# Will this change to a Trainium2 kernel pass its check?

The kernel runs 3 model parts in a row (gpt2xl, stablelm, starcoder3) on the 8 cores of one Trainium2 chip. It is written with Tile and Bass and kept as a source tree under src/, which a build step joins into one file. The check builds it, runs it in the instruction-level simulator with the race detector on, and compares the outputs with a reference. The source before the change passes.

## The change

~~~diff
--- a/src/common/norm.py
+++ b/src/common/norm.py
@@ -28,11 +28,13 @@
     s.last(m.pool, mv, m.minus_half)
     return root, mark
 def centred(m, s, line, out, src, mv, *ready):
+    if line is m.pool:
+        line.settle()
     line.wait(*ready)
     if line is m.act:
         inst = m.nc.scalar.activation(out, src, ACT.Identity, bias=mv[:, 3:4], scale=mv[:, 2:3])
     else:
-        inst = m.nc.vector.tensor_scalar(out, src, mv[:, 0:1], mv[:, 2:3], ALU.subtract, ALU.mult)
+        inst = line.e.tensor_scalar(out, src, mv[:, 0:1], mv[:, 2:3], ALU.subtract, ALU.mult)
     mark = line.tick(inst)
     s.last(line, out, src, mv)
     return mark
--- a/src/gpt2xl/front.py
+++ b/src/gpt2xl/front.py
@@ -31,7 +31,7 @@
             b = int(step[1:] or 0)
             if step[0] == "S":
                 scaled[b] = norm1.statistics(m, s, b, x[b], centred.get(b - 2))
-                if b == 5:
+                if b == 6:
                     pads.attention(m, s)
                     pads.head24(m, s)
                     pads.later(m, s)
@@ -39,7 +39,7 @@
                 g_a = g_a or consts.turned(m, s, m.stage1, m.cols1, 0, 26, m.bank[4])
                 centred[b] = norm1.centre(m, s, b, scaled[b], xhat_free.get(b - 3))
                 if b == 5:
-                    loads.out(m, s, centred[5])
+                    loads.out(m, s, centred[4], centred[5])
                     loads.mlp(m, s)
             elif step == "T6":
                 turned[b] = head24.turn(m, s, centred[b], m.xhat[0][0:96, :], m.bank[0:2], g_a)
--- a/src/gpt2xl/norm1.py
+++ b/src/gpt2xl/norm1.py
@@ -8,7 +8,8 @@
     return norm.scales(m, s, mv, c.EPS, norm.stats(m, s, x, c.CHUNKS, st, mv, (loaded, mv_free)), bias=False)[0]
 def centre(m, s, b, scaled, xhat_free):
     x, _, mv, xhat = tiles(m, b)
-    return norm.centred(m, s, m.dve, xhat, x, mv, scaled, xhat_free)
+    line = m.pool if b in (1, 3, 5) else m.dve
+    return norm.centred(m, s, line, xhat, x, mv, scaled, xhat_free)
 def columns(m, gain, bias):
     return [lambda k, r, at=at: m.cols1[0:r, at + k:at + k + 1] for at in (gain, bias)]
 def turn(m, s, b, mark, cols):
--- a/src/schedule.py
+++ b/src/schedule.py
@@ -92,6 +92,7 @@
     with section(m, "finish_b") as s:
         finish.run(m, s, (2, 3, 4, 5), m.bank[0:4], c1.CHUNKS)
     exchanges.send_y0(m, x, 1)
+def stablelm_rest(m):
     with section(m, "hidden_b") as s:
         names = ((m.w3[:, :, 0:384], "w_q"), (m.w3[:, :, 384:416], "w_k"), (m.w3[:, :, 416:448], "w_v"))
         weights(m, s, [(t, "starcoder3_" + name) for t, name in names])
@@ -117,6 +118,7 @@
             down2.short_chunks(m, s, n, m.bank[4 + 2 * n:6 + 2 * n])
     down2.scatter(m, x, 1)
 def starcoder3(m, x):
+    stablelm_rest(m)
     stablelm_down(m, x)
     with section(m, "project3") as s:
         warm.keep(m, s, m.bank[7], 8)
--- a/src/starcoder3/plan.py
+++ b/src/starcoder3/plan.py
@@ -20,9 +20,9 @@
     m.mixc = p("mixc", "D", 18432, [128, 24, 24])
     m.h3T = [p(f"h3T{i}", "G", 8192 + 768 * i, [128, n, 24]) for i, n in enumerate((16, 8))]
     m.q3 = p("q3", "B", 0, [24, 448], F32)
-    m.q72 = p("q72", "B", 1792, [72, 128], F32)
-    m.kn = p("kn", "B", 2304, [3, 256], F32)
-    m.vn = p("vn", "B", 3328, [3, 256], F32)
+    m.q72 = p("q72", "H", 0, [72, 128], F32)
+    m.kn = p("kn", "H", 512, [3, 256], F32)
+    m.vn = p("vn", "H", 1536, [3, 256], F32)
     m.vnb = p("vnb", "B", 4352, [3, 256])
     m.turn = [p(f"turn{i}", "B", 4864 + 512 * i, [72, 128], F32) for i in range(2)]
     m.turn += [p(f"turn{i}", "D", i * 1024, [3, 256], F32) for i in (2, 3)]
@@ -39,7 +39,7 @@
     m.pnew = p("pnew", "G", 1600, [3, 72])
     m.mixT3 = p("mixT3", "G", 1792, [128, 72])
     m.rs = p("rs", "G", 1984, [128, 72], F32)
-    m.mixall = p("mixall", "G", 2304, [128, 8, 72])
+    m.mixall = p("mixall", "H", 2560, [128, 8, 72])
     m.b3w = p("b3w", "F", 17792, [24, 448])
     m.gained3 = p("gained3", "D", 4096, [128, c.KT, 24], F32)
     m.mv3 = p("mv3", "K", 2272, [24, 4], F32)
~~~

## Review

The diff moves three centring steps to the pool engine, shifts front.py steps, splits a schedule function and moves starcoder3 tiles into region H. This read of src/schedule.py asks in what order the sections run and which function holds each one.

~~~text
$ cat -n src/schedule.py | sed -n '1,80p'
1	from concourse import mybir
2	from src.common import consts, exchange, warm
3	from src.common.lines import section
4	from src.common.stream import tiled
5	from src.gpt2xl import attention, down, exchanges, finish, front, head24, loads, norm2, pads, project, up, vectors
6	from src.gpt2xl import config as c1
7	from src.stablelm import config as c2
8	from src.stablelm import down as down2
9	from src.stablelm import enter as enter2
10	from src.stablelm import hidden as hidden2
11	from src.starcoder3 import constants as constants3
12	from src.starcoder3 import enter as enter3
13	from src.starcoder3 import keys as keys3
14	from src.starcoder3 import output as output3
15	from src.starcoder3 import project as project3
16	from src.starcoder3 import rotary as rotary3
17	from src.starcoder3 import scores as scores3
18	from src.starcoder3 import values as values3
19	def weights(m, s, names, *after):
20	    for dst, name in names:
21	        m.stream.load(s, dst, tiled(dst, m.ins[name]), *after)
22	def prologue(m):
23	    front.start(m)
24	    vectors.first(m)
25	    consts.make(m)
26	    scratch = m.mixT.rearrange("p k t -> p (k t)")
27	    consts.pick(m, scratch[:, 0:128].rearrange("p (r a) -> p r a", r=8))
28	    constants3.pick8(m, scratch[0:64, 128:192].rearrange("p (r a) -> p r a", r=8))
29	    constants3.make(m)
30	    pads.first(m)
31	def gpt2xl_attention(m, x):
32	    head24.gather(m, x)
33	    state = ({}, {}, {})
34	    attention.run_a(m, state)
35	    exchanges.scatter_mix(m, x, 0)
36	    with section(m, "own") as s:
37	        project.residual(m, s)
38	        constants3.signed_sine(m, s)
39	    attention.run_b(m, state)
40	    exchanges.scatter_mix(m, x, 1)
41	    with section(m, "b_down") as s:
42	        loads.bias_down(m, s)
43	    with section(m, "head24") as s:
44	        head24.attend(m, s, m.bank[0:5])
45	def gpt2xl_middle(m, x):
46	    with section(m, "project") as s:
47	        mixT = project.turned(m, s, m.bank[0:2])
48	        keys3.load(m, s, m.Kn, "k_past", m.pe.mark())
49	        pads.repeated(m, s)
50	        mark = project.multiply(m, s, mixT, m.bank[2:6])
51	        norm2.run(m, s, mark, m.bank[6:8] + m.bank[0:2])
52	    exchanges.gather_h2(m, x)
53	    with section(m, "keys") as s:
54	        norm2.with_bias(m, s)
55	        keys3.turn(m, s, m.bank[2:6])
56	def gpt2xl_up(m):
57	    def loads_of_the_next(mark):
58	        weights(m, s, [(m.wd2, "stablelm_w_down")], mark)
59	        keys3.load(m, s, m.V3, "v_past")
60	        hidden2.weights(m, s)
61	    with section(m, "up0") as s:
62	        up.run(m, s, 0, m.bank[0:4], loads_of_the_next)
63	    with section(m, "up1") as s:
64	        up.run(m, s, 1, m.bank[0:4])
65	def block(m, x, b, banks, before=None):
66	    with section(m, f"down{b}") as s:
67	        if before:
68	            before(s)
69	        down.run(m, s, b, banks)
70	    exchanges.scatter_part(m, x, b)
71	def gpt2xl_down(m, x):
72	    low, high = m.bank[0:4], m.bank[4:8]
73	    for b in range(3):
74	        block(m, x, b, (high, low)[b % 2])
75	    centred = {}
76	    def sums(s):
77	        mark = finish.run(m, s, (0, 1), low, c2.STATS, enter2.statistics(m, s))
78	        centred[0] = enter2.centre(m, s, mark)
79	    block(m, x, 3, low, sums)
80	    with section(m, "turn2") as s:
~~~

The lines gave the order of sections from prologue to the start of gpt2xl_down; the changed function lies further on. This read asks which sections follow line 80 and what the new function stablelm_rest takes over.

~~~text
$ cat -n src/schedule.py | sed -n '80,159p'
80	    with section(m, "turn2") as s:
81	        enter2.turn(m, s, centred[0], m.bank[0])
82	    enter2.gather(m, x)
83	    enter3.gather_residual(m, x)
84	    exchanges.send_y0(m, x, 0)
85	    block(m, x, 4, high)
86	    exchanges.store_y0(m, 0)
87	    block(m, x, 5, low)
88	def stablelm_up(m, x):
89	    with section(m, "hidden_a") as s:
90	        for f in range(3):
91	            hidden2.run(m, s, f, m.bank[4 + 2 * (f % 2):6 + 2 * (f % 2)])
92	    with section(m, "finish_b") as s:
93	        finish.run(m, s, (2, 3, 4, 5), m.bank[0:4], c1.CHUNKS)
94	    exchanges.send_y0(m, x, 1)
95	    with section(m, "hidden_b") as s:
96	        names = ((m.w3[:, :, 0:384], "w_q"), (m.w3[:, :, 384:416], "w_k"), (m.w3[:, :, 416:448], "w_v"))
97	        weights(m, s, [(t, "starcoder3_" + name) for t, name in names])
98	        wide = lambda name: m.ins["starcoder3_" + name][None, :].partition_broadcast(24)
99	        m.stream.load(s, m.b3w, [(m.b3w[:, a:a + n], wide(name)) for a, name, n in ((0, "b_q", 384), (384, "b_k", 32), (416, "b_v", 32))])
100	        m.stream.load(s, m.bo3w, [(m.bo3w, wide("b_o"))])
101	        for f in range(3, c2.FT):
102	            hidden2.run(m, s, f, m.bank[4 + 2 * (f % 2):6 + 2 * (f % 2)])
103	        down2.pad(m, s)
104	def stablelm_down(m, x):
105	    for n in range(4):
106	        with section(m, f"down2_{n}") as s:
107	            if not n:
108	                weights(m, s, [(m.wo3, "starcoder3_w_o")])
109	            down2.chunk(m, s, n, m.bank[n])
110	        if n % 2:
111	            enter3.gather_parts(m, x, n // 2)
112	    down2.scatter(m, x, 0)
113	    with section(m, "down2_4") as s:
114	        m.act.tick(m.nc.scalar.activation(m.warm, m.minus_half, mybir.ActivationFunctionType.Exp))
115	        s.last(m.act, m.warm, m.minus_half)
116	        for n in range(2):
117	            down2.short_chunks(m, s, n, m.bank[4 + 2 * n:6 + 2 * n])
118	    down2.scatter(m, x, 1)
119	def starcoder3(m, x):
120	    stablelm_down(m, x)
121	    with section(m, "project3") as s:
122	        warm.keep(m, s, m.bank[7], 8)
123	        ready = enter3.centre(m, s, enter3.rows(m, s, m.bank[0:4]))
124	        warm.keep(m, s, m.bank[7], 6)
125	        h3 = enter3.turn(m, s, ready, m.bank[0])
126	        warm.keep(m, s, m.bank[7], 5)
127	        project3.run(m, s, h3, m.bank[1])
128	    project3.scatter(m, x)
129	    with section(m, "finish2") as s:
130	        for n in range(2):
131	            down2.finish(m, s, n, m.bank[2 + 2 * n:4 + 2 * n])
132	    down2.send(m, x)
133	    with section(m, "scores3") as s:
134	        past, new = m.bank[1:3], m.bank[3]
135	        turned = rotary3.key(m, s)
136	        views, marks = scores3.past_scores(m, s, rotary3.query(m, s, m.bank[0]), past)
137	        new_mark = scores3.new_scores(m, s, rotary3.key_columns(m, s, m.bank[4], turned), new)
138	        m.sp.wait(new_mark)
139	    exchanges.store_y0(m, 1)
140	    with section(m, "values3") as s:
141	        mark = scores3.minus_max(m, s, views, marks, new_mark, new, past, m.bank[0])
142	        marks = scores3.exponentials(m, s, views, mark, new, past)
143	        values3.run(m, s, marks, m.bank[4], m.bank[5])
144	        warm.keep(m, s, m.bank[7], 12)
145	    values3.gather(m, x)
146	    with section(m, "output3") as s:
147	        m.sp.wait(output3.run(m, s, m.bank[6]))
148	    down2.store(m)
149	    output3.send(m, x)
150	def phase(m, sems, outs, *stages):
151	    with exchange.opened(m, outs, sems) as cc:
152	        x = exchange.Phase(m, cc)
153	        for stage in stages:
154	            stage(m, x)
155	        assert x.used == sems
156	def run(m):
157	    prologue(m)
158	    front.run(m)
159	    with section(m, "vectors") as s:
~~~

The diff makes the pool line run tensor_scalar after line.settle. This read of src/gpt2xl/front.py asks in what order the steps S, C and T run and what the moved pads calls and loads.out used to follow.

~~~text
$ cat -n src/gpt2xl/front.py | sed -n '1,70p'
1	from src.common import consts, warm
2	from src.common.lines import section
3	from src.gpt2xl import config as c
4	from src.gpt2xl import head24, loads, norm1, pads, qkv, vectors
5	ORDER = ("S0 S1 C0 S2 T0 C1 S3 T1 V0 C2 S4 T2 v0 V1 C3 S5 T3 v1 V2 C4 A0 v2 T4 C5 S6 A1 T5 C6 A2 T6 "
6	         "V3 v3 L V4 v4 B0 l V5 v5 B1 B2").split()
7	def start(m):
8	    m.pid = m.nc.sync.partition_id()
9	    with section(m, "start") as s:
10	        for b in range(3):
11	            loads.x(m, s, b, by=m.act)
12	def run(m):
13	    with section(m, "front") as s:
14	        x = [None] * 3
15	        w = {"V": loads.v(m, s)}
16	        x.append(loads.x(m, s, 3))
17	        bv = vectors.of_values(m, s)
18	        x.append(loads.x(m, s, 4))
19	        w["0"] = loads.qk(m, s, 0)
20	        x.append(loads.x(m, s, 5))
21	        stage = vectors.of_heads(m, s)
22	        w["1"], w["2"] = loads.qk(m, s, 1), loads.qk(m, s, 2)
23	        w24, owned, b24 = loads.head24(m, s)
24	        x.append(owned)
25	        tables = head24.load_tables(m, s)
26	        loads.bias_out(m, s)
27	        vectors.rest(m, s)
28	        g_a = None
29	        scaled, centred, turned, xhat_free, leave, used, cols = {}, {}, {}, {}, {}, 0, None
30	        for step in ORDER:
31	            b = int(step[1:] or 0)
32	            if step[0] == "S":
33	                scaled[b] = norm1.statistics(m, s, b, x[b], centred.get(b - 2))
34	                if b == 5:
35	                    pads.attention(m, s)
36	                    pads.head24(m, s)
37	                    pads.later(m, s)
38	            elif step[0] == "C":
39	                g_a = g_a or consts.turned(m, s, m.stage1, m.cols1, 0, 26, m.bank[4])
40	                centred[b] = norm1.centre(m, s, b, scaled[b], xhat_free.get(b - 3))
41	                if b == 5:
42	                    loads.out(m, s, centred[5])
43	                    loads.mlp(m, s)
44	            elif step == "T6":
45	                turned[b] = head24.turn(m, s, centred[b], m.xhat[0][0:96, :], m.bank[0:2], g_a)
46	            elif step[0] == "T":
47	                turned[b], xhat_free[b] = norm1.turn(m, s, b, centred[b], g_a)
48	                if b == 0:
49	                    warm.keep(m, s, m.bank[7], 5)
50	            elif step[0] == "v":
51	                leave[b](bv)
52	            else:
53	                bank, used = m.bank[4 + used % 4], used + 1
54	                if step[0] == "V":
55	                    leave[b] = qkv.values(m, s, b, bank, w["V"], *turned[b])
56	                elif step == "L":
57	                    qkv24 = head24.project(m, s, bank, b24, w24, *turned[6])
58	                elif step == "l":
59	                    head24.split(m, s, bank, qkv24)
60	                else:
61	                    cols = cols or consts.turned(m, s, m.stage1b, m.cols1, 26, 3, bank, stage)
62	                    half = int(step[0] == "B")
63	                    ready = [mark for i in range(3) for mark in turned[3 * half + i]]
64	                    qkv.heads(m, s, b, half, bank, cols, w[step[1]], *ready)
65	        head24.masks(m, s, tables)
~~~

The diff renames regions for q72, kn, vn and mixall in src/starcoder3/plan.py. This read asks which tiles of starcoder3 lie in region H and in region B.

~~~text
$ cat -n src/starcoder3/plan.py | sed -n '1,70p'
1	from src.common.arena import F32
2	from src.starcoder3 import config as c
3	def place(m):
4	    p = m.arena.place
5	    m.KT3 = p("KT3", "A", 24576, [128, c.PAIRS, c.NJ, 128])
6	    m.Kn = p("Kn", "E", 0, [128, c.PAIRS, c.NJ, 128])
7	    m.V3 = p("V3", "E", 0, [128, c.PAIRS, c.NJ, 128])
8	    m.y0odd = p("y0odd", "B", 16896, [64, 1600])
9	    m.w3 = p("w3", "B", 20800, [128, c.KT, 448])
10	    m.wo3 = p("wo3", "C", 0, [128, c.KT, 384])
11	    m.p16 = [p(f"p16{n}", "D", 2048 * n, [128, 1024]) for n in range(2)]
12	    m.p8 = [p(f"p8{n}", "D", 4096 + 2048 * n, [64, 1024]) for n in range(2)]
13	    m.y2 = p("y2", "E", 0, [24, 8, 384])
14	    m.x3 = p("x3", "D", 8192, [24, c.D])
15	    m.xhat3 = p("xhat3", "D", 14336, [24, 2048])
16	    m.y3 = p("y3", "D", 0, [24, 384])
17	    m.x3own = p("x3own", "D", 1024, [24, 384])
18	    m.q3low = p("q3low", "H", 0, [24, 448], F32)
19	    m.y3low = p("y3low", "H", 1792, [24, 384], F32)
20	    m.mixc = p("mixc", "D", 18432, [128, 24, 24])
21	    m.h3T = [p(f"h3T{i}", "G", 8192 + 768 * i, [128, n, 24]) for i, n in enumerate((16, 8))]
22	    m.q3 = p("q3", "B", 0, [24, 448], F32)
23	    m.q72 = p("q72", "B", 1792, [72, 128], F32)
24	    m.kn = p("kn", "B", 2304, [3, 256], F32)
25	    m.vn = p("vn", "B", 3328, [3, 256], F32)
26	    m.vnb = p("vnb", "B", 4352, [3, 256])
27	    m.turn = [p(f"turn{i}", "B", 4864 + 512 * i, [72, 128], F32) for i in range(2)]
28	    m.turn += [p(f"turn{i}", "D", i * 1024, [3, 256], F32) for i in (2, 3)]
29	    m.qr = p("qr", "B", 5888, [72, 128])
30	    m.kr = p("kr", "B", 6144, [3, 256])
31	    m.qT3 = p("qT3", "B", 6656, [128, 72])
32	    m.kT3 = p("kT3", "B", 6816, [128, 2, 3])
33	    m.mx3 = [p(f"mx3{i}", "B", 6848 + 160 * i, [128, 72]) for i in range(3)]
34	    m.snb = p("snb", "B", 7328, [3, 72])
35	    m.diag = p("diag", "B", 7488, [72, 72])
36	    m.neg72 = p("neg72", "B", 7648, [72, 1], F32)
37	    m.bo3w = p("bo3w", "B", 7680, [24, 384])
38	    m.P3 = p("P3", "G", 0, [128, c.NJ, c.NS])
39	    m.pnew = p("pnew", "G", 1600, [3, 72])
40	    m.mixT3 = p("mixT3", "G", 1792, [128, 72])
41	    m.rs = p("rs", "G", 1984, [128, 72], F32)
42	    m.mixall = p("mixall", "G", 2304, [128, 8, 72])
43	    m.b3w = p("b3w", "F", 17792, [24, 448])
44	    m.gained3 = p("gained3", "D", 4096, [128, c.KT, 24], F32)
45	    m.mv3 = p("mv3", "K", 2272, [24, 4], F32)
46	    m.cosb = p("cosb", "K", 3040, [72, 64])
47	    m.sinb = p("sinb", "K", 3168, [72, 64])
48	    m.ss = p("ss", "K", 3296, [72, 2, 64], F32)
49	    m.st3 = p("st3", "K", 1952, [24, 6, 6], F32)
50	    m.pick8 = p("pick8", "K", 3808, [64, 24])
51	    m.mask3 = p("mask3", "K", 3872, [3, 2, 3, 12])
~~~

The three results gave section order, front.py's step order and the tile regions: q3low and y3low lie in H at 0 and 1792, on bytes that the moved q72, kn, vn and mixall take. This read asks how schedule.run lists the phases and whether stablelm_rest crosses a phase boundary.

~~~text
$ cat -n src/schedule.py | sed -n '150,200p'
150	def phase(m, sems, outs, *stages):
151	    with exchange.opened(m, outs, sems) as cc:
152	        x = exchange.Phase(m, cc)
153	        for stage in stages:
154	            stage(m, x)
155	        assert x.used == sems
156	def run(m):
157	    prologue(m)
158	    front.run(m)
159	    with section(m, "vectors") as s:
160	        consts.turned(m, s, m.stage1c, m.cols1, 30, 33, m.bank[6])
161	        consts.turned(m, s, m.stage2, m.cols2, 0, 80, m.bank[7])
162	    phase(m, 5, [m.mixown, m.K24, m.V24], gpt2xl_attention)
163	    phase(m, 2, m.h2T, gpt2xl_middle)
164	    gpt2xl_up(m)
165	    phase(m, 11, [*m.recv, m.h1T, m.y0odd, *m.y0all], gpt2xl_down, stablelm_up)
166	    phase(m, 13, [*m.p16, *m.p8, *m.recv2, m.q72, m.kn, m.vn, m.mixall, m.y1all, m.y2], starcoder3)
~~~

The last phase opens with p16, p8, recv2, q72, kn, vn, mixall, y1all and y2, and starcoder3 with stablelm_rest runs inside it, so those tiles are now opened before hidden_b. schedule.py imports exchange from src.common. This read of src/common/exchange.py asks what opened does to the listed tiles.

~~~text
$ cat -n src/common/exchange.py | sed -n '1,80p'
1	from concourse import mybir
2	from concourse.replica_groups import get_cc_xor_peer_info
3	CHIP = [list(range(8))]
4	class Phase:
5	    def __init__(self, m, cc):
6	        self.m, self.cc, self.used = m, cc, 0
7	    def slot(self):
8	        self.used += 1
9	        return self.cc.sems[self.used - 1]
10	    def gather(self, out, src, pattern, **sizes):
11	        sem = self.slot()
12	        inc = self.cc.remote_dma_broadcast_einops(out, src, remote_sem=sem, repeat=pattern, sizes=sizes)
13	        self.cc.wait_inc(sem, inc, acquire=[out])
14	    def scatter(self, out, src, pattern, **sizes):
15	        sem = self.slot()
16	        inc = self.cc.remote_dma_broadcast_einops(out, src, remote_sem=sem, rearrange=pattern, sizes=sizes)
17	        self.cc.wait_inc(sem, inc, acquire=[out])
18	    def to_rank0(self, out, src):
19	        cc, sem, m = self.cc, self.slot(), self.m
20	        peers = [get_cc_xor_peer_info(rank, rank) for rank in range(1, 8)]
21	        for arm in m.tc.SwitchCoreId([mybir.EngineType.Pool]):
22	            rank = arm.logical % 8
23	            if rank:
24	                peer = get_cc_xor_peer_info(arm.logical, rank, node_id_4=arm.node_id_4)
25	                cc.remote_dma(out[rank], src, remote_sem=sem, pid=peer.peer_pid, routing_id=peer.peer_routing_id,
26	                              dma_engine_mask=peer.peer_dma_mask)
27	            else:
28	                cc.wait_entry_barrier(synchronizes=[out])
29	                cc.wait_inc(sem, sum(p.peer_dma_mask.bit_count() for p in peers), acquire=[out])
30	        m.nc.sync.dma_start(out[0], src)
31	def opened(m, outs, sems):
32	    return m.tc.collective(replica_groups=CHIP, sems=sems, shared_outs=outs)
~~~

exchange.opened hands the outs to tc.collective as shared_outs, and gather calls wait_inc with its out in acquire. The change lays q72, kn, vn, mixall at H 0, 512, 1536, 2560 over q3low and y3low. Who writes and reads q3low in src/starcoder3/project.py?

~~~text
$ cat -n src/starcoder3/project.py | sed -n '1,12p'
1	from src.common import gemm
2	from src.starcoder3 import config as c
3	def run(m, s, ready, bank):
4	    pairs = [(m.ident[0:24, 0:24], m.b3w)] + [(m.h3T[k // 16][:, k % 16, :], m.w3[:, k, :]) for k in range(c.KT)]
5	    (low, high), mark = gemm.twins(m, s, 24, 448, bank, pairs, ready[0], late=(17, ready[1]))
6	    gemm.summed(m, s, m.q3, low, high, m.q3low, mark, bank)
7	def scatter(m, x):
8	    x.scatter(m.q72, m.q3[:, 0:384].rearrange("t (h e) -> t h e", h=3), "R (S t) h e -> S (R t h) e")
9	    x.scatter(m.kn, m.q3[:, 384:416], "R (S t) n -> S t (R n)")
10	    x.scatter(m.vn, m.q3[:, 416:448], "R (S t) n -> S t (R n)")
~~~

q3low covers H 0 to 1792 (448 times 4) and is used by gemm.summed in project3, inside the phase whose outs q72, kn and vn start at H 0, 512, 1536. This grep asks where the library handles shared_outs and the entry barrier.

~~~text
$ grep -rnE 'shared_outs|wait_entry_barrier|synchronizes' lib/concourse
(library or docs, not printed)
~~~

The library grep named, among others, tile.py line 692 for shared_outs and lines 945 and 1200 for the barrier. This grep asks where gemm.summed writes low into its scratch.

~~~text
$ grep -rnE . src/common/gemm.py
1:from concourse import mybir
2:def chain(m, s, out, bank, pairs, *ready):
3:    m.pe.wait(*ready, *bank.freed)
4:    n = len(pairs)
5:    for k, (lhsT, rhs) in enumerate(pairs):
6:        inst = m.nc.tensor.matmul(out, lhsT, rhs, start=k == 0, stop=k == n - 1)
7:    mark = m.pe.tick(inst)
8:    _listed(m, s, [bank], pairs)
9:    return mark
10:def _listed(m, s, banks, pairs):
11:    seen = set()
12:    for t in (*(bank.f32 for bank in banks), *(t for pair in pairs for t in pair)):
13:        if t.tensor.name not in seen:
14:            seen.add(t.tensor.name)
15:            s.last(m.pe, t)
16:def twins(m, s, rows, cols, bank, pairs, *ready, late=(None, None)):
17:    parts = [bank.f32[a:a + rows, 0:cols] for a in (0, 64)]
18:    m.pe.wait(*ready, *bank.freed)
19:    n = len(pairs)
20:    for k, (lhsT, rhs) in enumerate(pairs):
21:        if k == late[0]:
22:            m.pe.wait(late[1])
23:        inst = m.nc.tensor.matmul(parts[k % 2], lhsT, rhs, start=k < 2, stop=k >= n - 2, tile_position=(0, 64 * (k % 2)))
24:    mark = m.pe.tick(inst)
25:    _listed(m, s, [bank], pairs)
26:    return parts, mark
27:def beside(m, s, rows, cols, banks, chains, *ready):
28:    outs = [bank.f32[a:a + rows, 0:cols] for bank, a in zip(banks, (0, 64))]
29:    m.pe.wait(*ready, *banks[0].freed, *banks[1].freed)
30:    n = len(chains[0])
31:    for k in range(n):
32:        for g in range(2):
33:            lhsT, rhs = chains[g][k]
34:            inst = m.nc.tensor.matmul(outs[g][:, 0:rhs.shape[-1]], lhsT, rhs, start=k == 0, stop=k == n - 1, tile_position=(0, 64 * g))
35:    mark = m.pe.tick(inst)
36:    _listed(m, s, banks, [*chains[0], *chains[1]])
37:    return outs, mark
38:def summed(m, s, out, low, high, tmp, mark, bank):
39:    m.act.wait(mark)
40:    a = m.act.tick(m.nc.scalar.copy(tmp, low))
(45 lines in all)
~~~

twins names late waits and summed copies low to tmp on act. This read of src/starcoder3/enter.py asks which phase receives gate project3, so whether a peer's q72 scatter can arrive while this core still uses q3low.

~~~text
$ cat -n src/starcoder3/enter.py | sed -n '1,60p'
1	from concourse import bass, mybir
2	from src.common import norm
3	from src.common.consts import rows_of
4	from src.starcoder3 import config as c
5	ALU = mybir.AluOpType
6	def gather_parts(m, x, n):
7	    x.gather(m.p16[n], m.part2[n][1:33:2, :], "R p n -> S (R p) n")
8	    x.gather(m.p8[n], m.part2[n][33:49:2, :], "R p n -> S (R p) n")
9	def gather_residual(m, x):
10	    x.gather(m.y0odd, m.y0[65:80:2, :], "R p n -> S (R p) n")
11	def rows(m, s, banks):
12	    nc, one, odd = m.nc, m.ident[0:24, 0:24], m.y0odd[0:24, :]
13	    for n in range(2):
14	        outs = [bank.f32[a:a + 24, :] for bank, a in zip(banks[2 * n:2 * n + 2], (0, 64))]
15	        m.pe.wait(*banks[2 * n].freed, *banks[2 * n + 1].freed)
16	        for k, (lhsT, t) in enumerate(((rows_of(m, 0, 24), m.p16[n]), (m.pick8, m.p8[n]))):
17	            for g in range(2):
18	                nc.tensor.matmul(outs[g], lhsT, t[:, 512 * g:512 * g + 512], start=not k, stop=False, tile_position=(0, 64 * g))
19	        for g in range(2):
20	            a = 1024 * n + 512 * g
21	            cut, at = min(512, 1600 - a), (0, 64 * g)
22	            if cut < 512:
23	                nc.tensor.matmul(outs[g][:, cut:512], one, odd[:, 0:512 - cut], start=False, stop=False, tile_position=at)
24	            inst = nc.tensor.matmul(outs[g][:, 0:cut], one, odd[:, a:a + cut], start=False, stop=True, tile_position=at)
25	            m.act.wait(m.pe.tick(inst))
26	            mark = m.act.tick(nc.scalar.copy(m.x3[:, a:a + 512], outs[g]))
27	            banks[2 * n + g].freed = (mark,)
28	            m.dve.wait(mark)
29	            mark = m.dve.tick(nc.vector.bn_stats(m.st3[:, 2 * n + g, :], m.x3[:, a:a + 512]))
30	        s.last(m.pe, m.pick, m.pick8, m.p16[n], m.p8[n], m.y0odd, m.ident, *(b.f32 for b in banks[2 * n:2 * n + 2]))
31	        s.last(m.act, m.x3, *(b.f32 for b in banks[2 * n:2 * n + 2]))
32	    s.last(m.dve, m.x3, m.st3)
33	    return mark
34	def centre(m, s, mark):
35	    root, _ = norm.scales(m, s, m.mv3, c.EPS, norm.aggregate(m, s, m.st3, m.mv3, 4, mark, again=2), bias=False)
36	    ready = norm.centred(m, s, m.dve, m.xhat3, m.x3[:, 0:2048], m.mv3, root)
37	    m.pool.wait(ready)
38	    whole = m.pool.tick(m.nc.gpsimd.tensor_copy(m.x3[:, 2048:3072], m.x3[:, 0:1024]))
39	    s.last(m.pool, m.x3)
40	    m.stream.load(s, m.x3own, [(m.x3own, m.x3[:, bass.ds(m.pid * 384, 384)])], whole, reads=(m.x3,))
41	    return ready
42	def turn(m, s, ready, bank):
43	    nc = m.nc
44	    ps = bank.bf16[:, 0:384].rearrange("p (k t) -> p k t", k=16)
45	    m.pe.wait(ready, *bank.freed)
46	    for k in range(16):
47	        inst = nc.tensor.transpose(ps[:, k, :], m.xhat3[:, 128 * k:128 * k + 128], m.ident[0:24, 0:24])
48	    m.dve.wait(m.pe.tick(inst))
49	    s.last(m.pe, m.xhat3, m.ident, bank.f32)
50	    marks = []
51	    for part, k, n in zip(m.h3T, (0, 16), (16, 8)):
52	        gain, bias = (m.cols2[:, a + k:a + k + n].unsqueeze(2).to_broadcast([128, n, 24]) for a in (32, 56))
53	        tmp = m.gained3[:, k:k + n, :]
54	        mark = m.dve.tick(nc.vector.tensor_tensor(tmp, ps[:, 0:n, :], gain, ALU.mult))
55	        m.dve.wait(mark)
56	        marks.append(m.dve.tick(nc.vector.tensor_tensor(part, tmp, bias, ALU.add)))
57	        s.last(m.dve, part)
58	    bank.freed = (mark,)
59	    s.last(m.dve, bank.f32, m.gained3, m.cols2)
60	    return marks
~~~

enter.py shows project3 waits on gathers p16 and p8. This read of src/common/norm.py asks which lines write mv and read x, and whether the pool centring has each wait it needs.

~~~text
$ cat -n src/common/norm.py | sed -n '1,38p'
1	from concourse import mybir
2	ALU = mybir.AluOpType
3	ACT = mybir.ActivationFunctionType
4	def stats(m, s, src, chunks, st, mv, ready, again=0):
5	    nc, n = m.nc, len(chunks)
6	    m.dve.wait(*ready)
7	    for i, (a, size) in enumerate(chunks):
8	        mark = m.dve.tick(nc.vector.bn_stats(st[:, i, :], src[:, a:a + size]))
9	    return aggregate(m, s, st, mv, n, mark, again)
10	def aggregate(m, s, st, mv, n, mark, again=0):
11	    nc = m.nc
12	    m.dve.wait(mark)
13	    if again:
14	        m.dve.wait(m.dve.tick(nc.vector.tensor_copy(st[:, n:n + again, :], st[:, 0:again, :])))
15	    mark = m.dve.tick(nc.vector.bn_aggr(mv[:, 0:2], st[:, 0:n + again, :]))
16	    s.last(m.dve, st, mv)
17	    return mark
18	def scales(m, s, mv, eps, mark, bias=True):
19	    g, lo, n = m.nc.gpsimd, mv.start_partition(), mv.shape[0]
20	    m.dve.wait(mark)
21	    m.pool.wait(m.dve.tick(m.nc.vector.tensor_scalar(mv[:, 1:2], mv[:, 1:2], eps, None, ALU.add)))
22	    m.pool.settle()
23	    root = m.pool.tick(g.tensor_tensor(mv[:, 2:3], mv[:, 1:2], m.minus_half[lo:lo + n, :], ALU.pow))
24	    s.last(m.dve, mv)
25	    if bias:
26	        m.pool.wait(root)
27	        mark = m.pool.tick(g.tensor_scalar(mv[:, 3:4], mv[:, 0:1], mv[:, 2:3], -1.0, ALU.mult, ALU.mult))
28	    s.last(m.pool, mv, m.minus_half)
29	    return root, mark
30	def centred(m, s, line, out, src, mv, *ready):
31	    line.wait(*ready)
32	    if line is m.act:
33	        inst = m.nc.scalar.activation(out, src, ACT.Identity, bias=mv[:, 3:4], scale=mv[:, 2:3])
34	    else:
35	        inst = m.nc.vector.tensor_scalar(out, src, mv[:, 0:1], mv[:, 2:3], ALU.subtract, ALU.mult)
36	    mark = line.tick(inst)
37	    s.last(line, out, src, mv)
38	    return mark
~~~

This read asks in lib/concourse/tile.py, around line 945 that the library grep named for the barrier, what a broadcast send waits for before it writes the peers' out.

~~~text
$ cat -n lib/concourse/tile.py | sed -n '925,1004p'
(library or docs, not printed)
~~~

norm.py shows the dve statistics and pool root precede a centring, and tile.py 968 to 1004 shows a broadcast taking the entry-barrier wait if no earlier operation of that collective in the same basic block has taken it. No lines showed a peer's q72 send waiting for the receiver's q3low use. hidden.py and stream.py were not read and stay open, weighed as lesser. Does the check report a race on that memory?

## Verdict

1. The change moves centrings 1, 3 and 5 to pool, the pads to S6, hidden_b into the last phase, and q72, kn, vn, mixall to zone H.
2. Centring: settle plus the scaled mark cover mv (norm.py 18 to 38); S3 waits for centred[1]; loads.out gets centred[4] and centred[5], covering dve and pool reads of x. Closed.
3. hidden_b: the phase now opens ahead of it. hidden.py and stream.py were unread: open.
4. Main risk: q3low occupies H 0 to 1792 (448 times 4). q72 at 0, kn at 512 and vn at 1536 lie on it. gemm.summed copies into q3low on act in project3, after the phase has declared these outs. Earlier they lay in B, apart from q3low. A peer's scatter follows the entry barrier and its own q3. It needs this core's down2 parts but nothing after this core's q3low use. A faster peer can write q72 during that use, and wait_inc comes later.
5. Item 4 likely fires as a race.

Forecast: data race.

## The check

~~~text
tile_stack_gpt2xl_stablelm_starcoder3.py: 44 modules, 1667 lines
E   concourse.bass_interp.WorkerRaceCondition: Worker process crashed during simulation: 1 (exit code 1), 2 (exit code 1), 3 (exit code 1), 4 (exit code 1), 5 (exit code 1), 6 (exit code 1), 7 (exit code 1), 8 (exit code 1)
E   Worker 1 raised bass_rust.RaceCondition: Multi-core race on timed_kernel/kn_238: prior op issued by core 0, current op issued by core 7 (detected on core 0)
E   WRITE(timed_kernel/kn_238) without proper synchronization with prior op READ(timed_kernel/q3low_231) which is core 0 DVE instruction #232, but this WRITE is only synchronized with core 0 DVE instructions through #217.
E   Prior Instruction I-4118 : DVE TensorTensor wait:S[line_pe]>=179 out=[dt.float32@timed_kernel/q3_236_set:[[448, 24], [1, 448]]] in=[dt.float32@timed_kernel/q3low_231_set:[[448, 24], [1, 448]], dt.float32@bank1_set+32768:[[512, 24], [1, 448]]] op=AluOpType.add  update:S[line_dve]++1 layer=timed_kernel
E   Current Instruction I-4137 :  PL RemoteDMABroadcastHostgenTriggerAnt wait:S[DMAHOSTGEN2_88]>=112 out=[dt.float32@timed_kernel/kn_238_set:[[256, 3], [1, 256]]] in=[dt.float32@timed_kernel/q3_236_set+384:[[448, 24], [1, 32]]] contiguous_bytes=128 remote_sem=116 remote_sem_name=collective_2_88 local_sem_update=SyncUpdate(sync_type='semaphore', id=136, ant_name='DMAHOSTGEN2_88', update_mode='sem-add-imm', update_value=16, update_reg=None) src_stride_d=786432 src_stride_i=262144 src_stride_j=0 dst_stride_s=128 dst_stride_i=262144 dst_stride_j=0 dim_i=3 dim_j=1 dst_shared=False cce=0 cce_dtype=0 replica_group_size=8 port_peer_only=False  layer=timed_kernel
E   Prior READ AP: PhysicalAccessPattern(ap=[[448, 24], [1, 448]], offset=0, dtype=dt.float32, dynamic_ap_info=None, memref='timed_kernel/q3low_231', memsetref='timed_kernel/q3low_231_set', shape_register=None, bass_ap=None)
E   Current WRITE AP: PhysicalAccessPattern(ap=[[256, 3], [1, 32]], offset=224, dtype=dt.float32, dynamic_ap_info=None, memref='timed_kernel/kn_238', memsetref='timed_kernel/kn_238_set', shape_register=None, bass_ap=None)
E   Shadow view of prior READ:2071
E   Shadow view of current WRITE:2104
E   Prior Instruction Traceback:
E     File "test_sim_stack_gpt2xl_stablelm_starcoder3.py", line 1161, in test_tile_stack_gpt2xl_stablelm_starcoder3
E       _rtest()
E     File "test_sim_stack_gpt2xl_stablelm_starcoder3.py", line 867, in test_tile_stack_gpt2xl_stablelm_starcoder3
E       _ret = tile_stack_gpt2xl_stablelm_starcoder3_kernel(tc, ins, outs)
E     File "src/main.py:30, in tile_stack_gpt2xl_stablelm_starcoder3_kernel
E       schedule__run(m)
E     File "src/schedule.py:168, in schedule__run
E       schedule__phase(m, 13, [*m.p16, *m.p8, *m.recv2, m.q72, m.kn, m.vn, m.mixall, m.y1all, m.y2], schedule__starcoder3)
E     File "src/schedule.py:156, in schedule__phase
E       stage(m, x)
E     File "src/schedule.py:129, in schedule__starcoder3
E       starcoder3_project__run(m, s, h3, m.bank[1])
E     File "src/starcoder3/project.py:6, in starcoder3_project__run
E       common_gemm__summed(m, s, m.q3, low, high, m.q3low, mark, bank)
E     File "src/common/gemm.py:42, in common_gemm__summed
E       d = m.dve.tick(m.nc.vector.tensor_tensor(out, tmp, high, common_gemm__mybir.AluOpType.add))
E   Current Instruction Traceback:
E     File "test_sim_stack_gpt2xl_stablelm_starcoder3.py", line 1161, in test_tile_stack_gpt2xl_stablelm_starcoder3
E       _rtest()
E     File "test_sim_stack_gpt2xl_stablelm_starcoder3.py", line 867, in test_tile_stack_gpt2xl_stablelm_starcoder3
E       _ret = tile_stack_gpt2xl_stablelm_starcoder3_kernel(tc, ins, outs)
E     File "src/main.py:30, in tile_stack_gpt2xl_stablelm_starcoder3_kernel
E       schedule__run(m)
E     File "src/schedule.py:168, in schedule__run
E       schedule__phase(m, 13, [*m.p16, *m.p8, *m.recv2, m.q72, m.kn, m.vn, m.mixall, m.y1all, m.y2], schedule__starcoder3)
E     File "src/schedule.py:156, in schedule__phase
E       stage(m, x)
E     File "src/schedule.py:130, in schedule__starcoder3
E       starcoder3_project__scatter(m, x)
E     File "src/starcoder3/project.py:9, in starcoder3_project__scatter
...
E       trigger = self.tc.nc.gpsimd.remote_dma_broadcast_einops(
E     File "concourse/bass.py", line 830, in remote_dma_broadcast_einops
E   (The other workers' errors are in this exception's `raised`, and on stderr.)
1 failed
~~~

## Finding the cause

The race detector names kn written by another core's scatter while DVE reads q3low in gemm.summed, with q3low still at H 0. This grep asks for every tile that src places in zone H.

~~~text
$ grep -rnE '"H"' src
src/starcoder3/plan.py:18:    m.q3low = p("q3low", "H", 0, [24, 448], F32)
src/starcoder3/plan.py:19:    m.y3low = p("y3low", "H", 1792, [24, 384], F32)
src/starcoder3/plan.py:23:    m.q72 = p("q72", "H", 0, [72, 128], F32)
src/starcoder3/plan.py:24:    m.kn = p("kn", "H", 512, [3, 256], F32)
src/starcoder3/plan.py:25:    m.vn = p("vn", "H", 1536, [3, 256], F32)
src/starcoder3/plan.py:42:    m.mixall = p("mixall", "H", 2560, [128, 8, 72])
src/common/tables.py:14:    m.stage2 = p("stage2", "H", 768, [80, 128])
src/gpt2xl/plan.py:26:    m.xres = p("xres", "H", 0, [96, c.D], F32)
src/gpt2xl/plan.py:33:    m.stage1 = p("stage1", "H", 0, [26, 128])
src/gpt2xl/plan.py:34:    m.stage1b = p("stage1b", "H", 256, [3, 128])
src/gpt2xl/plan.py:35:    m.stage1c = p("stage1c", "H", 512, [33, 128])
~~~

Zone H lists q3low and y3low, the four moved tiles, stage2, xres and three stages; none is placed above H 3712 apart from xres. This read of src/starcoder3/output.py asks whether y3low, on bytes of mixall, is written only after mixall is read.

~~~text
$ cat -n src/starcoder3/output.py | sed -n '1,16p'
1	from src.common import gemm
2	from src.starcoder3 import config as c
3	def run(m, s, bank):
4	    v, marks = m.nc.vector, []
5	    for g in range(2):
6	        src = m.mixall.rearrange("p c (g t x) -> p g x c t", g=2, t=3)[:, g]
7	        marks.append(m.dve.tick(v.tensor_copy(m.mixc[:, 12 * g:12 * g + 12, :].rearrange("p x (c t) -> p x c t", c=8), src)))
8	    s.last(m.dve, m.mixall, m.mixc)
9	    one = m.ident[0:24, 0:24]
10	    pairs = [(one, m.x3own), (one, m.bo3w)] + [(m.mixc[:, h, :], m.wo3[:, h, :]) for h in range(24)]
11	    (low, high), mark = gemm.twins(m, s, 24, 384, bank, pairs, *marks)
12	    gemm.summed(m, s, m.y3, low, high, m.y3low, mark, bank)
13	    return marks[0]
14	def send(m, x):
15	    x.gather(m.y2, m.y3, "R t n -> S t R n")
16	    m.nc.sync.dma_start(m.outs[2], m.y2.rearrange("t r n -> t (r n)"))
~~~

This grep asks which code uses xres, whose bytes fill zone H on its 96 partitions, so that a q3low above H 3712 meets no live tile.

~~~text
$ grep -rnE 'xres|stage2' src
src/schedule.py:163:        consts.turned(m, s, m.stage2, m.cols2, 0, 80, m.bank[7])
src/common/tables.py:14:    m.stage2 = p("stage2", "H", 768, [80, 128])
src/gpt2xl/norm2.py:11:    ready = [norm.centred(m, s, line, m.xhat2[:, a:b], m.xres[:, a:b], mv, one)
src/gpt2xl/norm2.py:22:    mark = m.pool.tick(m.nc.gpsimd.tensor_tensor(m.xres, m.xres, m.rowd, ALU.add))
src/gpt2xl/norm2.py:23:    s.last(m.pool, m.xres, m.rowd)
src/gpt2xl/project.py:7:    m.pool.tick(m.nc.gpsimd.tensor_tensor(m.xres, m.xown, m.rowb, ALU.add))
src/gpt2xl/project.py:8:    s.last(m.pool, m.xres, m.xown, m.rowb)
src/gpt2xl/project.py:29:        mark = m.dve.tick(nc.vector.tensor_tensor(m.xres[:, a:a + size], ps, m.xres[:, a:a + size], ALU.add))
src/gpt2xl/project.py:33:        mark = m.dve.tick(nc.vector.bn_stats(m.st[0][0:c.ROWS, n, :], m.xres[:, a:a + size]))
src/gpt2xl/project.py:34:    s.last(m.dve, m.xres, m.st[0])
src/gpt2xl/plan.py:26:    m.xres = p("xres", "H", 0, [96, c.D], F32)
src/gpt2xl/vectors.py:24:        parts += row_parts(m.stage2, i[name], at, n)
src/gpt2xl/vectors.py:25:    m.stream.load(s, m.stage2, parts)
src/gpt2xl/finish.py:14:            out, x = m.y0[lo:lo + n, a:a + size], m.xres[lo:lo + n, a:a + size]
src/gpt2xl/finish.py:17:            s.last(m.dve, use[g].f32, m.xres, m.y0)
~~~

This read of src/starcoder3/rotary.py asks which engines read kn, vn and q72.

~~~text
$ cat -n src/starcoder3/rotary.py | sed -n '1,43p'
1	from concourse import mybir
2	from src.starcoder3 import config as c
3	ALU = mybir.AluOpType
4	def turned(m, s, line, out, src, n, tmps, *ready):
5	    v, h = line.e, src.shape[1]
6	    t1, t2 = (t[0:n, 0:h * 128].rearrange("p (h b e) -> p h b e", h=h, b=2) for t in tmps)
7	    line.wait(*ready)
8	    v.tensor_tensor(t1, src, m.cosb[0:n, :].unsqueeze(1).unsqueeze(2).to_broadcast([n, h, 2, 64]), ALU.mult)
9	    for b in range(2):
10	        mark = line.tick(v.tensor_tensor(t2[:, :, b, :], src[:, :, 1 - b, :], m.ss[0:n, b, :].unsqueeze(1).to_broadcast([n, h, 64]), ALU.mult))
11	    line.wait(mark)
12	    mark = line.tick(v.tensor_tensor(out, t1, t2, ALU.add))
13	    s.last(line, out, src, m.cosb, m.ss, *tmps)
14	    return mark
15	def query(m, s, bank):
16	    halves = lambda t: t.rearrange("p (h b e) -> p h b e", h=1, b=2)
17	    q = turned(m, s, m.dve, halves(m.qr), halves(m.q72), 72, m.turn[0:2])
18	    tp = bank.bf16[:, 0:72]
19	    m.pe.wait(q, *bank.freed)
20	    m.dve.wait(m.pe.tick(m.nc.tensor.transpose(tp, m.qr, m.ident[0:72, 0:72])))
21	    s.last(m.pe, m.qr, m.ident, bank.f32)
22	    for g in range(2):
23	        dst = m.qT3.rearrange("p (g t r h) -> p g t r h", g=2, t=3, r=4)[:, g]
24	        mark = m.dve.tick(m.nc.vector.tensor_copy(dst, tp[:, 36 * g:36 * g + 36].rearrange("p (r t h) -> p t r h", r=4, t=3)))
25	    bank.freed = (mark,)
26	    s.last(m.dve, m.qT3, bank.f32)
27	    return mark
28	def key(m, s):
29	    halves = lambda t: t.rearrange("p (h b e) -> p h b e", h=2, b=2)
30	    m.pool.tick(m.nc.gpsimd.tensor_copy(m.vnb, m.vn))
31	    s.last(m.pool, m.vnb, m.vn)
32	    return turned(m, s, m.pool, halves(m.kr), halves(m.kn), 3, m.turn[2:4])
33	def key_columns(m, s, bank, ready):
34	    tp = bank.bf16
35	    m.pe.wait(ready, *bank.freed)
36	    for g in range(2):
37	        inst = m.nc.tensor.transpose(tp[:, 4 * g:4 * g + 3], m.kr[:, 128 * g:128 * g + 128], m.ident[0:3, 0:3])
38	    m.act.wait(m.pe.tick(inst))
39	    s.last(m.pe, m.kr, m.ident, bank.f32)
40	    mark = m.act.tick(m.nc.scalar.copy(m.kT3, tp[:, 0:8].rearrange("p (g t) -> p g t", g=2)[:, :, 0:3]))
41	    bank.freed = (mark,)
42	    s.last(m.act, m.kT3, bank.f32)
43	    return mark
~~~

This read of src/stablelm/hidden.py asks whether hidden_b, now inside the last phase, uses bytes of p16, p8, recv2 or y2.

~~~text
$ cat -n src/stablelm/hidden.py | sed -n '1,27p'
1	from concourse import mybir
2	from src.common import gemm
3	from src.common.stream import tiled
4	from src.stablelm import config as c
5	ACT = mybir.ActivationFunctionType
6	ALU = mybir.AluOpType
7	def weights(m, s):
8	    g, u = m.ins["stablelm_w_gate"], m.ins["stablelm_w_up"]
9	    m.stream.load(s, m.wg, tiled(m.wg, g[:, 0:640]))
10	    m.stream.load(s, m.wu, tiled(m.wu, u[:, 0:640]))
11	    m.stream.load(s, m.wgu, tiled(m.wgu[:, :, 0:64], g[:, 640:704]) + tiled(m.wgu[:, :, 64:128], u[:, 640:704]))
12	def run(m, s, f, banks):
13	    nc, out = m.nc, []
14	    for w, bank in ((m.wg, banks[0]), (m.wu, banks[1])) if f < 5 else ((m.wgu, banks[0]),):
15	        cols = slice(128 * f, 128 * f + 128) if f < 5 else slice(0, 128)
16	        pairs = [(w[:, k, cols], m.h1T[:, 0:12, 16 * k:16 * k + 16]) for k in range(c.KT)]
17	        out.append((bank.f32[:, 0:c.T], gemm.chain(m, s, bank.f32[:, 0:c.T], bank, pairs)))
18	    r, gate, up = (128, out[0][0], out[-1][0]) if f < 5 else (64, out[0][0][0:64, :], out[0][0][64:128, :])
19	    tmp, hid = m.silu[f % 2][0:r, :], m.hid2[f // 5]
20	    m.act.wait(out[0][1], *m.silu_free[f % 2])
21	    a = m.act.tick(nc.scalar.activation(tmp, gate, ACT.Silu))
22	    m.dve.wait(a, out[-1][1])
23	    d = m.dve.tick(nc.vector.tensor_tensor(hid[0:r, f % 5, :], tmp, up, ALU.mult))
24	    banks[0].freed, banks[1].freed, m.silu_free[f % 2] = (a, d) if f == 5 else (a,), (d,), (d,)
25	    s.last(m.act, banks[0].f32, m.silu[f % 2])
26	    s.last(m.dve, banks[f < 5].f32, m.silu[f % 2], hid)
27	    return out[-1][1]
~~~

This read of src/stablelm/down.py asks what down2.pad writes.

~~~text
$ cat -n src/stablelm/down.py | sed -n '1,49p'
1	from concourse import mybir
2	from src.common import flip, gemm
3	from src.common.consts import rows_of
4	from src.stablelm import config as c
5	ALU = mybir.AluOpType
6	OWN = slice(64, 96)
7	def units(m, f):
8	    return m.hid2[f // 5][0:c.frows(f), f % 5, :]
9	def chunk(m, s, n, bank):
10	    a = 512 * n
11	    ps = bank.f32[:, 0:512]
12	    pairs = [(units(m, f)[:, 0:128], m.wd2[0:c.frows(f), f, a:a + 512]) for f in range(c.FT)]
13	    mark = gemm.chain(m, s, ps, bank, pairs)
14	    flip.copied(m, s, (m.dve, m.act)[n % 2], m.part2[n // 2][:, a % 1024:a % 1024 + 512], ps, mark, bank)
15	def short_chunks(m, s, n, banks):
16	    cols = [slice(1024 * n + 512 * g, 1024 * n + 512 * g + 512) for g in range(2)]
17	    chains = [[(units(m, f)[:, 128:192], m.wd2[0:c.frows(f), f, cols[g]]) for f in range(c.FT)] for g in range(2)]
18	    outs, mark = gemm.beside(m, s, 64, 512, banks, chains)
19	    for g, line in enumerate((m.dve, m.act)):
20	        flip.copied(m, s, line, m.part2[2][0:64, cols[g]], outs[g], mark, banks[g])
21	def pad(m, s):
22	    m.pool.settle()
23	    m.pool.tick(m.nc.gpsimd.memset(m.part2[2][64:128, :], 0.0))
24	    s.last(m.pool, m.part2[2])
25	def scatter(m, x, j):
26	    for n in range(2) if not j else (2,):
27	        out = m.recv2[0][:, 1024 * n:1024 * n + 1024] if not j else m.recv2[1]
28	        x.scatter(out, m.part2[n], "R (S a) n -> S (R a) n")
29	def finish(m, s, n, banks):
30	    y, one = m.y0[OWN, :], m.ident[OWN, OWN]
31	    outs = [bank.f32[a:a + 32, :] for bank, a in zip(banks, (0, 64))]
32	    m.pe.wait(*banks[0].freed, *banks[1].freed)
33	    for g in range(2):
34	        a, at = 1024 * n + 512 * g, (0, 64 * g)
35	        for j in range(2):
36	            m.nc.tensor.matmul(outs[g], rows_of(m, 16 * j, 32), m.recv2[j][:, a:a + 512], start=not j, stop=False, tile_position=at)
37	        cut = min(512, c.DIN - a)
38	        at = (64, 64 * g)
39	        if cut < 512:
40	            m.nc.tensor.matmul(outs[g][:, cut:512], one, y[:, 0:512 - cut], start=False, stop=False, tile_position=at)
41	        inst = m.nc.tensor.matmul(outs[g][:, 0:cut], one, y[:, a:a + cut], start=False, stop=True, tile_position=at)
42	        m.act.wait(m.pe.tick(inst))
43	        banks[g].freed = (m.act.tick(m.nc.scalar.copy(m.y1[OWN, a:a + 512], outs[g])),)
44	    s.last(m.pe, m.pick, m.ident, m.y0, *m.recv2, *(b.f32 for b in banks))
45	    s.last(m.act, m.y1, *(b.f32 for b in banks))
46	def send(m, x):
47	    x.gather(m.y1all, m.y1[OWN, :], "R (j a) n -> S (j R a) n", j=2)
48	def store(m):
49	    m.nc.sync.dma_start(m.outs[1], m.y1all[0:192, :], cond=m.pid == 0, max_dma_last_dim=2048)
~~~

output.py shows y3low written on act after PE waits for both mixall reads on dve, and finish.py reads xres, run in finish_b ahead of the phase. hidden.py names C, G, B tiles and down2.pad part2, none of them p16, p8, recv2 or y2. Does the kernel pass once q3low starts at H 3712?

The detector names a write of kn, sent by core 7 from project.py line 9, against core 0's DVE read of q3low at gemm.py line 42. plan.py places q3low at H 0 to 1792 (448 times 4); the change placed q72 at H 0, kn at H 512 and vn at H 1536. These outs are declared when the phase opens, so core 0's ready signal is sent before its own project3. After that core 7 still needs core 0's down2 parts, through p16 and p8, but its send waits for its own q3 and not for core 0's gemm.summed. The wait_inc comes after the scatter and so does not order q3low with it. In B the outs lay apart from q3low. The placement line of the change for kn set it off.

~~~diff
--- a/src/starcoder3/plan.py
+++ b/src/starcoder3/plan.py
@@ -15,7 +15,7 @@
     m.xhat3 = p("xhat3", "D", 14336, [24, 2048])
     m.y3 = p("y3", "D", 0, [24, 384])
     m.x3own = p("x3own", "D", 1024, [24, 384])
-    m.q3low = p("q3low", "H", 0, [24, 448], F32)
+    m.q3low = p("q3low", "H", 3712, [24, 448], F32)
     m.y3low = p("y3low", "H", 1792, [24, 384], F32)
     m.mixc = p("mixc", "D", 18432, [128, 24, 24])
     m.h3T = [p(f"h3T{i}", "G", 8192 + 768 * i, [128, n, 24]) for i, n in enumerate((16, 8))]
~~~

The kernel likely passes. mixall ends at H 3712 (2560 plus 8 times 72 times 2) and q3low at 5504 (3712 plus 1792), below zone K at 6400 (208512 minus 202112), so q3low no longer lies on any phase out. y3low on mixall is ordered through PE.

~~~text
tile_stack_gpt2xl_stablelm_starcoder3.py: 44 modules, 1667 lines
Relative error of output 0 in the simulator: 3.959e-03
Relative error of output 1 in the simulator: 5.572e-03
Relative error of output 2 in the simulator: 6.181e-03
1 passed
~~~

## Why

In src/starcoder3/plan.py the change placed q72, kn and vn at H 0, 512 and 1536, on bytes of q3low (H 0 to 1792). These three are outs of the last phase, which opens before project3. The race detector named core 7's write of kn, from project.py line 9, against core 0's DVE read of q3low in gemm.summed: nothing ordered that write after the read. Moving q3low alone to H 3712, with the rest of the change kept, passed; the message names kn, and the runs do not isolate q72 or vn.

In these runs, q3low failed on bytes of an out that a peer's scatter wrote without waiting for its use in the open phase, and held apart from those outs, at H 0 before the change and at H 3712 after the patch.

Read before the verdict: src/schedule.py:1-80, src/schedule.py:80-159, src/gpt2xl/front.py:1-70, src/starcoder3/plan.py:1-70, src/schedule.py:150-200, src/common/exchange.py:1-80, src/starcoder3/project.py:1-12, src/starcoder3/enter.py:1-60, src/common/norm.py:1-38, lib/concourse/tile.py:925-1004.
